# Will this change to a Trainium2 kernel pass its check?

The kernel runs 3 model parts in a row (falcon, hunyuan, whisper) on the 8 cores of one Trainium2 chip. It is written with Tile and Bass and kept as a source tree under src/, which a build step joins into one file. The check builds it, runs it in the instruction-level simulator with the race detector on, and compares the outputs with a reference. The source before the change passes.

## The change

~~~diff
--- a/src/hunyuan/ffn.py
+++ b/src/hunyuan/ffn.py
@@ -41,7 +41,7 @@
             env.nc.vector.tensor_tensor(t, ps, self.gate[0:n, c], ALU.mult)
             env.nc.vector.tensor_tensor(self.y[:, c], t, self.x[0:n, c], ALU.add)
         gens = [sums.run(self.pieces, m0, count, slice(0, n), close, banks, sum_banks, stream, early) for m0, count in chunks]
-        return gens[0] if len(gens) == 1 else ffn.lagged(gens, len(recv_at))
+        return gens[0] if len(gens) == 1 else ffn.lagged(gens, len(recv_at) - 1)
 ALL_CHUNKS = ((0, D // 128),)
 assert NEXT + MORE == 96 and CHUNKS
 
--- a/src/hunyuan/stages.py
+++ b/src/hunyuan/stages.py
@@ -189,17 +189,17 @@
         part.y = self.y_next = env.tile("h_y_next", [NEXT, D], BF, self.map.hand.start)
         self.y_more = env.tile("h_y_more", [MORE, D], BF, self.xb_at)
         self.more = Part(env, "h_more", MORE, self.x_more, self.gates[1], self.y_more)
-        with self.more.opened(self.map.more.again()) as send:
-            send(self.more_t)
-        env.fill(8.0)
+        env.fill(5.5)
         run(part.up(self.b_up, 1, span, (0, 1, 2)))
         down = part.down(self.late_rows[2], ALL_CHUNKS, span.sub(MH * 4 * NEXT * 8), span, (0, 1, 2), (3, 4, 5), early=True)
         run(until_sent(down))
-        env.fill(6.0)
-        env.filler.add(self.feed_more(self.map.more_hid.again()))
+        env.fill(5.5)
         with env.exchange.open(x) as ex:
             run(down)
             ex.gather(self.y_next[:, 0:x.shape[1]], "R p f -> S (R p) f")
+        with self.more.opened(self.map.more.again()) as send:
+            send(self.more_t)
+        return self.feed_more(self.map.more_hid.again())
     def feed_more(self, span):
         env = self.env
         yield from self.more.up(self.b_up, 2, span, (6, 7), last=True)
--- a/src/sbuf_map.py
+++ b/src/sbuf_map.py
@@ -35,7 +35,7 @@
         self.next = at(p0, 10752, "rows for the next layer")
         self.more = at(p0 + 10752, HALL, "the other rows, gathered")
         self.more_hid = at(self.audio.end, 2560 + 8192, "hidden of the other rows")
-        self.small3 = at(self.keep.start, 8192 + 5760, "third layer's small tiles")
+        self.small3 = at(self.keep.start + 1024, 8192 + 5760, "third layer's small tiles")
         self.rows3 = at(self.mem.start, quarter, "third layer's rows")
         self.temp3 = self.tail
 
--- a/src/schedule.py
+++ b/src/schedule.py
@@ -49,10 +49,9 @@
     hunyuan.norm3()
     x_at = sbuf_map.hand.start + D * 2
     x = env.tile("w_x", [WT, WD], BF, x_at)
-    hunyuan.feed_next(x[:])
-    env.fill(4.0)
+    more = hunyuan.feed_next(x[:])
     def close():
         env.filler.finish()
         hunyuan.store()
-    whisper.run(x, x_at, falcon.store, close)
+    whisper.run(x, x_at, more, falcon.store, close)
 
--- a/src/whisper/stages.py
+++ b/src/whisper/stages.py
@@ -34,7 +34,7 @@
         env.nc.vector.tensor_copy(b_ck[:, 0:2], two["b"])
         env.nc.vector.tensor_copy(b_ck[:, 2:3], one["b"])
         yield from cross_kv.run(env, self.mems, self.b_cv, b_ck[:], self.k_t, self.v, self.mem_at, self.map.frames_t, banks)
-    def run(self, x, y_at, quiet, close):
+    def run(self, x, y_at, more, quiet, close):
         env, ins, nc, cols = self.env, self.env.ins, self.env.nc, self.cols
         keep, span, temp = self.map.small3.again(), self.map.rows3.again(), self.map.temp3
         x1 = env.tile("w_x1", [T, D], F32, keep)
@@ -46,8 +46,10 @@
         mix = env.tile("w_mix", [T, HEADS, E], BF, keep)
         h = env.tile("w_h", [128, KD, T], BF, keep)
         nc.gpsimd.memset(v[:], 1.0)
+        norm_turn(env, h, x, EPS, cols["g_a"], cols["b_a"], temp.again(), "w_n", (4, 5), 9.0)
+        env.filler.finish()
         cross_kv.swap(env, self.k_t, self.v)
-        norm_turn(env, h, x, EPS, cols["g_a"], cols["b_a"], temp.again(), "w_n", (4, 5), 6.0)
+        env.filler.add(more)
         names = ["w_wqkv0", f"w_wqkv{KD // 2}"]
         ps = self_attn.project(env, h, [env.stream.take(n) for n in names], bias, 3, (0, 1, 2))
         env.stream.done(*names)
~~~

## Review

The diff moves small3 by 1024 bytes in src/sbuf_map.py and reorders the more rows around the third layer. From the whole map: which regions lie at keep.start, audio.end and mem.start, and how much room has small3 before its neighbour?

~~~text
$ cat -n src/sbuf_map.py | sed -n '1,70p'
1	from src.common.arena import Span
2	from src.falcon.ffn import RECVS, SENDS, SLOT
3	TOTAL = 212736
4	CONST, RING, HAND, KEEP = 2560, 57 * 1024, 5632, 27 * 1024
5	SMALL, ATT = 10 * 1024, 25088
6	HALL = 16896
7	X1 = 8192
8	class SbufMap:
9	    def __init__(self):
10	        span = Span(0, TOTAL, "sbuf")
11	        self.const, self.ring = span.sub(CONST, "constants"), span.sub(RING, "ring")
12	        self.hand = span.sub(HAND, "hand-over")
13	        self.keep = span.sub(KEEP, "kept")
14	        self.work = work = span.sub(span.left, "work")
15	        w, rest = work.start, work.start + SMALL + ATT
16	        assert ATT == HALL + X1
17	        def at(start, size, name):
18	            assert start + size <= work.end, name
19	            return Span(start, size, name)
20	        self.hall = at(w + SMALL, HALL, "h of all tokens")
21	        self.late_x = at(rest, 16384, "x1, xb and rows")
22	        p0 = rest + 16384
23	        quarter = (SENDS + RECVS) * SLOT // 4
24	        self.exps = at(p0, quarter, "P of head 0"), at(p0 + 2 * quarter, quarter, "P of head 1")
25	        self.pads = at(p0 + quarter, quarter, "self attention")
26	        self.mem = at(p0 + 3 * quarter, quarter, "audio frames")
27	        self.qkv = at(p0 + 4 * quarter, 14592, "q, k, v and mix")
28	        self.b_down = at(self.qkv.end, 3072, "row of w_down")
29	        self.tail = at(work.end - 12288, 12288, "rows and first norm")
30	        self.cross = at(p0, 3 * quarter, "cross attention")
31	        assert self.b_down.end <= self.tail.start
32	        self.audio = at(w, SMALL + HALL - 2560, "cross keys and values")
33	        self.audio_w = at(w + SMALL + HALL, 8192, "w_ck"), at(work.end - 8192, 8192, "w_cv")
34	        self.frames_t = self.audio.end, self.qkv.start + 11008
35	        self.next = at(p0, 10752, "rows for the next layer")
36	        self.more = at(p0 + 10752, HALL, "the other rows, gathered")
37	        self.more_hid = at(self.audio.end, 2560 + 8192, "hidden of the other rows")
38	        self.small3 = at(self.keep.start, 8192 + 5760, "third layer's small tiles")
39	        self.rows3 = at(self.mem.start, quarter, "third layer's rows")
40	        self.temp3 = self.tail
~~~

The map puts keep at 66560 to 94208, work from 94208, p0 at 145920, more at 156672 to 173568, more_hid at 118784 to 129536, and small3 inside keep. rows3 starts at mem.start, which depends on the unread quarter. Following the hunk in src/hunyuan/stages.py: which tiles feed the more rows, where do they lie, and what follows feed_more?

~~~text
$ cat -n src/hunyuan/stages.py | sed -n '150,229p'
150	            att.sums(g, 4, 5)
151	            upto = (g + 1) * N4 // 128
152	            turn_all(env, mix_t[:, done:upto, :], flat[:, 128 * done:], OWN, 128, upto - done, (4,))
153	            done = upto
154	        def take(n, ps):
155	            at, width = BLOCKS3[n]
156	            c = slice(at, at + width)
157	            nc.vector.tensor_tensor(self.x1[:, c], ps, self.x1[:, c], ALU.add)
158	            nc.vector.bn_stats(self.stats[:, n, :], self.x1[:, c])
159	        names = [f"h_wco{k}" for k in range(KD)]
160	        cross.output(env, mix_t, lambda k: env.stream.take(names[k])[:, 0, :], b_co, names, take, (0, 1, 2))
161	    def norm3(self):
162	        env, nc, span = self.env, self.env.nc, Span(self.map.qkv.start + 8448, 6144)
163	        temp = Span(self.map.cross.start + 12288, 6144)
164	        self.next_t = env.tile("h_next_t", [128, KD, NEXT], BF, span)
165	        self.more_t = env.tile("h_more_t", [128, KD, MORE], BF, span)
166	        self.x_more = env.tile("h_x_more", [MORE, D], F32, self.map.late_x.start + D * 6)
167	        mv, inv = env.tile("h_n3_mv", [OWN, 2], F32, temp), env.tile("h_n3_inv", [OWN, 1], F32, temp)
168	        xn = env.tile("h_n3_xn", [OWN, D], BF, temp)
169	        nc.vector.bn_aggr(mv[:], self.stats[:])
170	        inv_sqrt(env, inv[:], mv[:, 1:2], EPS, temp, "h_n3")
171	        normalize(env, xn[:], self.x1[:], mv[:, 0:1], inv[:])
172	        env.fill(5.0)
173	        parts = [env.bank("h_n3_ps", [128, 6, OWN], BF, b) for b in (4, 5)]
174	        for k in range(KD):
175	            nc.tensor.transpose(parts[k // 6][:, k % 6, :], xn[:, 128 * k:128 * k + 128], env.consts.ident[0:OWN, 0:OWN])
176	        def modulate_part(dst, t0, n):
177	            for k in range(KD):
178	                c = slice(k, k + 1)
179	                env.evac.affine(dst[:, k, :], parts[k // 6][:, k % 6, t0:t0 + n], self.mod[4][:, c], self.mod[3][:, c])
180	        self.part = Part(env, "h_next", NEXT, self.x1, self.gates[1])
181	        with self.part.opened(self.map.next.again()) as send:
182	            modulate_part(self.next_t, 0, NEXT)
183	            send(self.next_t)
184	        modulate_part(self.more_t, NEXT, MORE)
185	        nc.gpsimd.dma_start(out=self.x_more[:], in_=self.x1[NEXT:OWN, :])
186	    def feed_next(self, x):
187	        env, part, span = self.env, self.part, self.map.next.again()
188	        span.take(part.bytes)
189	        part.y = self.y_next = env.tile("h_y_next", [NEXT, D], BF, self.map.hand.start)
190	        self.y_more = env.tile("h_y_more", [MORE, D], BF, self.xb_at)
191	        self.more = Part(env, "h_more", MORE, self.x_more, self.gates[1], self.y_more)
192	        with self.more.opened(self.map.more.again()) as send:
193	            send(self.more_t)
194	        env.fill(8.0)
195	        run(part.up(self.b_up, 1, span, (0, 1, 2)))
196	        down = part.down(self.late_rows[2], ALL_CHUNKS, span.sub(MH * 4 * NEXT * 8), span, (0, 1, 2), (3, 4, 5), early=True)
197	        run(until_sent(down))
198	        env.fill(6.0)
199	        env.filler.add(self.feed_more(self.map.more_hid.again()))
200	        with env.exchange.open(x) as ex:
201	            run(down)
202	            ex.gather(self.y_next[:, 0:x.shape[1]], "R p f -> S (R p) f")
203	    def feed_more(self, span):
204	        env = self.env
205	        yield from self.more.up(self.b_up, 2, span, (6, 7), last=True)
206	        yield from self.more.down(self.late_rows[2], CHUNKS, self.map.next.again(), span, (6, 7), (6, 7), "late")
207	        env.stream.done(*[f"h_wdn{m}" for m in range(0, MH, 2)])
208	        self.every = env.nc.dram_tensor("hunyuan_every", [8, OWN, D], BF, addr_space="Shared")
209	        env.exchange.run([(self.every[:, 0:NEXT, :], self.y_next[:], {"repeat": "R p f -> S R p f"}),
210	                          (self.every[:, NEXT:OWN, :], self.y_more[:], {"repeat": "R p f -> S R p f"})], "late")
211	    def store(self):
212	        for block in BLOCKS[0:2]:
213	            dst, src = rows_in_order(self.every, *block, D)(self.env.outs[1])
214	            self.env.nc.sync.dma_start(out=dst, in_=src)
~~~

The read showed more_t behind next_t in the span at qkv.start + 8448, x_more at late_x.start + 6D, and feed_more using map.next again for down and banks 6 and 7. The send of more_t now comes after ex.gather. Following the call more.opened: from where is Part imported, and how does Hunyuan place its tiles in keep?

~~~text
$ cat -n src/hunyuan/stages.py | sed -n '1,78p'
1	from contextlib import contextmanager
2	from src.common.arena import Span
3	from src.common.ffn import until_sent
4	from src.common.norms import inv_sqrt, norm_turn, normalize
5	from src.common.order import merge, run
6	from src.common.owners import BLOCKS, MORE, NEXT, rows_in_order
7	from src.common.turn import turn_all
8	from src.common.types import ALU, BF, F32
9	from src.common.vectors import Columns, row, rows_of
10	from src.hunyuan import cross, cross_kv, modulate, plan, qkv
11	from src.hunyuan.config import (BLOCKS3, CHUNKS, D, E, EPS, HEADS, KD, M_ROW, MEM, MH, MINE, N4, OWN, ROOT, SCALE, T,
12	                                TILES, V_W)
13	from src.hunyuan.ffn import ALL_CHUNKS, Part
14	from src.hunyuan.self_attn import SelfAttention
15	class Hunyuan:
16	    def __init__(self, env, sbuf_map):
17	        self.env, self.map = env, sbuf_map
18	        keep = sbuf_map.keep.again()
19	        self.small = keep.sub(1024)
20	        self.keep = keep.sub(keep.left)
21	    def fetch(self, temp):
22	        env, ins = self.env, self.env.ins
23	        w_mod, w_ckv = plan.loads_before(ins)
24	        env.stream.side(w_ckv, temp)
25	        self.text = cross_kv.inputs(env, temp)
26	        self.cond = modulate.inputs(env, temp)
27	        self.w_up0 = plan.up_loads(ins)[0]
28	        self.vec = (Columns(env, "h_gain", [(n, ins[f"hunyuan_g_{n}"], E) for n in ("qn", "kn", "cqn", "ckn")], self.small),
29	                    Columns(env, "h_bup", [("b", ins["hunyuan_b_up"], 128)], self.small))
30	        env.stream.side(w_mod, self.keep.start)
31	    def before(self, temp, banks):
32	        env, keep = self.env, self.keep
33	        span = temp.sub(6 * 1024)
34	        temp = temp.sub(temp.left)
35	        self.k_all = env.tile("h_k_all", [128, 8, MINE, MEM], BF, keep)
36	        self.v_all = env.tile("h_v_all", [128, 8, 2, MINE, V_W], BF, keep)
37	        g = self.vec[0].turn(self.small, banks[0])
38	        for n in g:
39	            env.nc.vector.tensor_scalar_mul(g[n], g[n], ROOT * (SCALE if "q" in n else 1.0))
40	        self.gain = {n: v[0:E, :] for n, v in g.items()}
41	        self.b_up = self.vec[1].turn(self.small, banks[1])["b"]
42	        yield 0.1
43	        silu = modulate.condition(env, self.cond[0], span, banks[0])
44	        self.finish_kv = yield from cross_kv.run(env, *self.text, self.gain["ckn"], self.k_all, self.v_all, temp, banks)
45	        every = yield from modulate.compute(env, silu, self.cond[1], span, banks)
46	        self.mod_at = every, keep.sub(keep.left), span
47	    def send_before(self):
48	        every, span, temp = self.mod_at
49	        raw, self.gates = modulate.fetch(self.env, every, span, temp)
50	        self.finish_kv()
51	        self.mod_at = raw, span
52	    def modulation(self, bank):
53	        self.mod = modulate.columns(self.env, *self.mod_at, bank)
54	    def attention_input(self, x):
55	        env, ins, temp = self.env, self.env.ins, self.map.tail.again()
56	        self.x = x
57	        self.rows = rows_of(env, "h_bqkv", [ins[f"hunyuan_b_{n}"] for n in "qkv"], temp), row(env, "h_bo", ins["hunyuan_b_o"], temp)
58	        mine = env.tile("h_ht", [128, KD, OWN], BF, temp)
59	        self.h = env.tile("h_hall", [128, KD, T], BF, self.map.hall.start)
60	        @contextmanager
61	        def opened():
62	            with env.exchange.open(self.h[:].rearrange("p k (r t) -> p k r t", t=OWN)) as ex:
63	                yield lambda: ex.gather(mine[:], "R p k t -> S p k R t")
64	        norm_turn(env, mine, x, EPS, self.mod[1], self.mod[0], temp, "h_n1", (0, 1), 6.0, opened)
65	        env.stream.hold(self.h[:])
66	    def projections(self, between):
67	        env, nc, span = self.env, self.env.nc, self.map.qkv.again()
68	        q, k = (env.tile(n, [128, MINE, T], BF, span) for n in ("h_q", "h_k"))
69	        v = env.tile("h_v", [128, TILES, MINE, V_W], BF, span)
70	        self.mix = env.tile("h_mix", [OWN, 8, MINE, E], BF, span)
71	        nc.gpsimd.memset(q[64:128, :, :], 0.0)
72	        nc.gpsimd.memset(k[64:128, :, :], 0.0)
73	        nc.gpsimd.memset(k[M_ROW:M_ROW + 2, :, :], 1.0)
74	        nc.gpsimd.memset(v[:, :, :, E:V_W], 1.0)
75	        project = qkv.Project(env, self.h, self.rows[0], (self.gain["qn"], self.gain["kn"]), q, k, v, self.map.exps)
76	        ps = project.multiply(0, (0, 1, 2, 3), 4)
77	        for pair in range(qkv.PAIRS):
78	            n = project.norm(pair, ps)
~~~

The map and the hunk left open what fills keep and what runs in the window where the more rows now wait. Following whisper.run from the hunk in src/whisper/stages.py: which tiles does it allocate in small3 and rows3, in what order, and with which banks?

~~~text
$ cat -n src/whisper/stages.py | sed -n '1,80p'
1	from src.common.arena import Span
2	from src.common.norms import norm_turn
3	from src.common.types import BF, F32
4	from src.common.vectors import Columns, row, rows_of
5	from src.whisper import cross, cross_kv, ffn, plan, self_attn, wide
6	from src.whisper.config import D, E, EPS, G, HALF, HEADS, KD, R_TILES, SCALE, T, V_W
7	class Whisper:
8	    def __init__(self, env, sbuf_map):
9	        self.env, self.map = env, sbuf_map
10	    def make_room(self):
11	        env = self.env
12	        self.keep = self.map.audio.again()
13	        self.k_t = env.tile("w_ck_t", [128, 2, HEADS, HALF], BF, self.keep)
14	        self.v = env.tile("w_cv", [128, R_TILES, HEADS, V_W], BF, self.keep)
15	    def fetch_vectors(self):
16	        env, ins, temp = self.env, self.env.ins, Span(self.map.hand.start + 4096, 1536)
17	        vec = [(n, ins[f"whisper_{n}"], 128) for n in ("g_a", "b_a", "g_c", "b_c", "g_m", "b_m")]
18	        cb = ins["whisper_b_ck"]
19	        self.vec = [Columns(env, "w_vec", vec, temp), Columns(env, "w_bck2", [("b", cb[0:256], 128)], temp),
20	                    Columns(env, "w_bck1", [("b", cb[256:G], 64)], temp)]
21	        self.b_cv = row(env, "w_bcv", ins["whisper_b_cv"], temp)
22	    def fetch(self):
23	        for load, span in zip(plan.loads_before(self.env.ins), self.map.audio_w):
24	            self.env.stream.side(load, span.start)
25	        mem = self.map.mem.start
26	        self.mem_at, self.mems = (mem, mem + 2560, mem + 5120), {}
27	        for j in range(3):
28	            cross_kv.fetch(self.env, self.mems, j, self.mem_at)
29	        cross_kv.constant_rows(self.env, self.k_t)
30	    def before(self, banks):
31	        env = self.env
32	        self.cols, two, one = (v.turn(self.keep, banks[0]) for v in self.vec)
33	        b_ck = env.tile("w_bck", [128, 3], F32, self.keep)
34	        env.nc.vector.tensor_copy(b_ck[:, 0:2], two["b"])
35	        env.nc.vector.tensor_copy(b_ck[:, 2:3], one["b"])
36	        yield from cross_kv.run(env, self.mems, self.b_cv, b_ck[:], self.k_t, self.v, self.mem_at, self.map.frames_t, banks)
37	    def run(self, x, y_at, quiet, close):
38	        env, ins, nc, cols = self.env, self.env.ins, self.env.nc, self.cols
39	        keep, span, temp = self.map.small3.again(), self.map.rows3.again(), self.map.temp3
40	        x1 = env.tile("w_x1", [T, D], F32, keep)
41	        b_cq, b_up, b_down = (row(env, f"w_b{n}", ins[f"whisper_b_{n}"], keep) for n in ("cq", "up", "down"))
42	        bias = rows_of(env, "w_bqkv", [ins[f"whisper_b_{n}"] for n in "qkv"], span)
43	        b_o, b_co = (row(env, f"w_b{n}", ins[f"whisper_b_{n}"], span) for n in ("o", "co"))
44	        q_t, k_t = (env.tile(n, [128, HEADS, T], BF, keep) for n in ("w_q", "w_k"))
45	        v = env.tile("w_v", [T, HEADS, V_W], BF, keep)
46	        mix = env.tile("w_mix", [T, HEADS, E], BF, keep)
47	        h = env.tile("w_h", [128, KD, T], BF, keep)
48	        nc.gpsimd.memset(v[:], 1.0)
49	        cross_kv.swap(env, self.k_t, self.v)
50	        norm_turn(env, h, x, EPS, cols["g_a"], cols["b_a"], temp.again(), "w_n", (4, 5), 6.0)
51	        names = ["w_wqkv0", f"w_wqkv{KD // 2}"]
52	        ps = self_attn.project(env, h, [env.stream.take(n) for n in names], bias, 3, (0, 1, 2))
53	        env.stream.done(*names)
54	        t = temp.again()
55	        self_attn.to_rows(env, q_t, ps[0], SCALE, t, 3)
56	        self_attn.to_rows(env, k_t, ps[1], 1.0, t, 4)
57	        env.evac.copy(v[:, :, 0:E], ps[2][:].rearrange("p (h e) -> p h e", h=HEADS))
58	        env.fill(0.5)
59	        self_attn.attend(env, q_t, k_t, v, mix, t, (5, 3, 4))
60	        t = temp.again()
61	        every = wide.gather_mix(env, mix, t, 4)
62	        env.fill(6.0)
63	        wide.project(env, "o", every, b_o, x, x1, t, 0)
64	        norm_turn(env, h, x1[:], EPS, cols["g_c"], cols["b_c"], temp.again(), "w_n", (4, 5), 11.0)
65	        t = temp.again()
66	        q_t = env.tile("w_cq", [128, HEADS, T], BF, t)
67	        nc.gpsimd.memset(q_t[E:128, :, :], 0.0)
68	        ps = self_attn.project(env, h, [env.stream.take("w_wcq")], b_cq, 1, (0,))
69	        env.stream.done("w_wcq")
70	        env.fill(1.0)
71	        self_attn.to_rows(env, q_t, ps[0], SCALE, t, 4)
72	        env.fill(1.0)
73	        quiet()
74	        cross.attend(env, q_t, self.k_t, self.v, mix, t, (0, 2), 4, (0, 1), 5)
75	        t = temp.again()
76	        every = wide.gather_mix(env, mix, t, 4)
77	        env.fill(6.0)
78	        wide.project(env, "co", every, b_co, x1, x1, t, 0)
79	        norm_turn(env, h, x1[:], EPS, cols["g_m"], cols["b_m"], temp.again(), "w_n", (4, 5), 11.0)
80	        close()
~~~

Both reads together: b_up is turned into small, the first 1024 bytes of keep, and more.up reads it later now; the gates come out of the same keep region, which small3's new end (keep.start + 14976) reaches towards. Whisper puts x1 and biases there. How do condition, compute and the start of fetch in src/hunyuan/modulate.py place their tiles, and with which sizes?

~~~text
$ grep -rnE . src/hunyuan/modulate.py
1:from src.common.types import ACTF, ALU, BF, F32
2:from src.common.vectors import add_row, row
3:from src.hunyuan.config import D, KD, OWN
4:WIDTH = 6 * D // 8
5:PART = WIDTH // 3
6:def inputs(env, temp):
7:    cond = env.tile("h_cond", [KD, 128], BF, temp)
8:    env.stream.load(cond[:], env.ins["hunyuan_cond"][0, :].rearrange("(k p) -> k p", p=128))
9:    return cond, row(env, "h_bmod", env.ins["hunyuan_b_mod"], temp)
10:def condition(env, cond, temp, bank):
11:    nc = env.nc
12:    ps = env.bank("h_cond_ps", [128, KD], BF, bank)
13:    nc.tensor.transpose(ps[:], cond[:], env.consts.ident[0:KD, 0:KD])
14:    c = env.tile("h_cond_col", [128, KD], F32, temp)
15:    th = env.tile("h_tanh", [128, KD], F32, temp)
16:    s = env.tile("h_silu", [128, KD], BF, temp)
17:    nc.vector.tensor_copy(c[:], ps[:])
18:    nc.scalar.activation(th[:], c[:], ACTF.Tanh, scale=0.5)
19:    nc.vector.scalar_tensor_tensor(th[:], th[:], 1.0, c[:], ALU.add, ALU.mult)
20:    nc.vector.tensor_scalar_mul(s[:], th[:], 0.5)
21:    return s
22:def compute(env, s, bias, temp, banks):
23:    nc = env.nc
24:    out = env.tile("h_mod_row", [1, WIDTH], F32, temp)
25:    w = env.stream.take("h_wmod")
26:    for n in range(3):
27:        c = slice(PART * n, PART * n + PART)
28:        ps = env.bank("h_mod_ps", [1, PART], F32, banks[n % len(banks)])
29:        add_row(env, ps[:], bias[:, c], 1)
30:        for k in range(KD):
31:            nc.tensor.matmul(ps[:], s[:, k:k + 1], w[:, k, c], start=False, stop=k == KD - 1)
32:        env.evac.copy(out[:, c], ps[:])
33:        yield 2.2
34:    mine = nc.dram_tensor("h_mod_mine", [WIDTH], F32)
35:    every = nc.dram_tensor("h_mod_all", [6 * D], F32)
36:    nc.gpsimd.dma_start(out=mine[:].unsqueeze(0), in_=out[:])
37:    env.exchange.gather(every[:], mine[:], "R e -> S (R e)", "side")
38:    return every
39:def fetch(env, every, span, temp):
40:    raw = env.tile("h_mod_raw", [6 * KD, 128], F32, temp)
(56 lines in all)
~~~

Part, named in the hunk of src/hunyuan/stages.py, was imported but not yet seen, and its lag count changes from len(recv_at) to one less. How many receive slots and generators are there, and from where do gate, y and the hidden rows come?

~~~text
$ cat -n src/hunyuan/ffn.py | sed -n '1,50p'
1	from contextlib import contextmanager
2	from src.common import ffn
3	from src.common.owners import MORE, NEXT
4	from src.common.types import ALU, BF, F32
5	from src.hunyuan.config import CHUNKS, D, KD, MH
6	class Part:
7	    def __init__(self, env, name, n, x, gate, y=None):
8	        self.env, self.name, self.n, self.x, self.gate, self.y = env, name, n, x, gate, y
9	        self.bytes = 8 * KD * n * 2
10	    @contextmanager
11	    def opened(self, span, stream=None):
12	        env, self.span = self.env, span
13	        self.h = env.tile(self.name + "_hall", [128, 8, KD, self.n], BF, span.start)
14	        with env.exchange.open(self.h[:].rearrange("p r k t -> p r (k t)"), stream=stream) as ex:
15	            yield lambda mine: ex.gather(mine[:].rearrange("p k t -> p (k t)"))
16	    def up(self, bias, groups, span, banks, last=False):
17	        env, n = self.env, 8 // groups
18	        self.hid = env.tile(self.name + "_hid", [128, MH, 8 * self.n], BF, span)
19	        cores = [slice(n * g, n * g + n) for g in range(groups)]
20	        hids = [self.hid[:, :, c.start * self.n:c.stop * self.n] for c in cores]
21	        self.pieces = [(hid, lambda send, j, c=c: send[:, c, j, :], lambda ps: ps.rearrange("p (r t) -> p r t", t=self.n))
22	                       for c, hid in zip(cores, hids)]
23	        for m in range(MH):
24	            w = env.stream.take(f"h_wup{m // 3 * 3}")
25	            for g in range(groups):
26	                us, _ = ffn.up(env, lambda k: w[:, k, 128 * (m % 3):128 * (m % 3) + 128], KD, self.h, cores[g], m, hids[g],
27	                                       bias[:, m:m + 1], banks[(m * groups + g) % len(banks)])
28	                yield us
29	            if last and m % 3 == 2:
30	                env.stream.done(f"h_wup{m - 2}")
31	    def down(self, bias, chunks, recvs, span, banks, sum_banks, stream=None, early=False):
32	        env, n = self.env, self.n
33	        size, sends = max(c for _, c in chunks) * n * 8 * 2, self.span.again() if len(chunks) > 1 else span
34	        send_at = [sends.take(size) for _ in chunks]
35	        recv_at = [recvs.take(size) for _ in range(recvs.left // size)]
36	        sums = ffn.Sums(env, lambda m, c: env.stream.take(f"h_wdn{m // 2 * 2}")[:, m % 2, c], MH, bias, send_at, recv_at)
37	        temp = env.tile(self.name + "_yt", [n, 512], F32, span)
38	        sums.few = span if len(chunks) == 1 else None
39	        def close(ps, c):
40	            t = temp[:, 0:c.stop - c.start]
41	            env.nc.vector.tensor_tensor(t, ps, self.gate[0:n, c], ALU.mult)
42	            env.nc.vector.tensor_tensor(self.y[:, c], t, self.x[0:n, c], ALU.add)
43	        gens = [sums.run(self.pieces, m0, count, slice(0, n), close, banks, sum_banks, stream, early) for m0, count in chunks]
44	        return gens[0] if len(gens) == 1 else ffn.lagged(gens, len(recv_at))
45	ALL_CHUNKS = ((0, D // 128),)
46	assert NEXT + MORE == 96 and CHUNKS
~~~

The printed part of src/hunyuan/modulate.py stops inside fetch, so the place of the gates is still open; the recv list takes recvs.left // size slots. Which constants in src/hunyuan/config.py set MH, CHUNKS, MINE, MEM and V_W?

~~~text
$ grep -rnE '^((    )*(def|class|assert|while|for|with|yield|if|return).*|[A-Z_0-9, ]+=.*)$' src/hunyuan/config.py
2:T, D, HID = 768, 1408, 6144
3:OWN, TILES = OWN2, 6
4:HEADS, E = 16, 88
5:MINE = 2
6:KD, MH = D // 128, HID // 8 // 128
7:MEM, MEM_D = 256, 1024
8:KM = MEM_D // 128
9:EPS = 1e-6
10:SCALE = 0.106600358
11:ROOT = float(E) ** 0.5
12:N4 = D // 4
13:BLOCKS3 = ((0, 512), (512, 512), (1024, 384))
14:CHUNKS = ((0, 3), (3, 3), (6, 3), (9, 2))
15:M_ROW = 96
16:V_W = E + 2
~~~

The hunk in src/hunyuan/ffn.py passes the generators of Sums.run to ffn.lagged, both from src/common/ffn.py. How does Sums.run take its recv slots, and how does one come to be used twice?

~~~text
$ cat -n src/common/ffn.py | sed -n '1,80p'
1	from contextlib import nullcontext
2	from src.common.order import pe_us
3	from src.common.types import ACTF, BF, F32
4	from src.common.vectors import add_row
5	SENT = 0.0
6	def up(env, weight, kd, h, cores, m, hid, bias, bank):
7	    nc, t = env.nc, h.shape[3]
8	    n = cores.stop - cores.start
9	    ps = env.bank("up_ps", [128, n, t], F32, bank)
10	    for k in range(kd):
11	        nc.tensor.matmul(ps[:], weight(k), h[:, cores, k, :], start=k == 0, stop=k == kd - 1)
12	    last = nc.scalar.activation(hid[:, m, :], ps[:].rearrange("p r t -> p (r t)"), ACTF.Gelu_apprx_tanh, bias=bias)
13	    return pe_us(kd * n * t), last
14	def down(env, weight, mh, hid, bank):
15	    ps = env.bank("dn_ps", [128, hid.shape[2]], F32, bank)
16	    for m in range(mh):
17	        env.nc.tensor.matmul(ps[:], weight(m), hid[:, m, :], start=m == 0, stop=m == mh - 1)
18	    return ps
19	def total(env, recv, bias, rows, bank):
20	    nc, count, n = env.nc, recv.shape[2], rows.stop - rows.start
21	    ps = env.bank("sum_ps", [128, 128 * count], F32, bank)
22	    add_row(env, ps[rows, :], bias, n)
23	    for j in range(count):
24	        for r in range(8):
25	            nc.tensor.matmul(ps[rows, 128 * j:128 * j + 128], recv[:, r, j, :], env.consts.ident[:],
26	                             start=False, stop=j == count - 1 and r == 7)
27	    return ps[rows, :]
28	def total_few(env, recv, bias, n, span, banks):
29	    nc, count = env.nc, recv.shape[2]
30	    ps = env.bank("few_ps", [128, count, n], F32, banks[0])
31	    for r in range(8):
32	        nc.tensor.matmul(ps[:], env.consts.ident[:], recv[:, r, :, :], start=r == 0, stop=r == 7)
33	    sums = env.tile("few_sums", [128, count, n], F32, span)
34	    nc.vector.tensor_copy(sums[:], ps[:])
35	    blocks = []
36	    for i, j0 in enumerate(range(0, count, 4)):
37	        k = min(4, count - j0)
38	        out = env.bank("few_out", [n, 128 * k], F32, banks[i])
39	        add_row(env, out[:], bias[:, 128 * j0:128 * (j0 + k)], n)
40	        for j in range(k):
41	            nc.tensor.matmul(out[:, 128 * j:128 * j + 128], sums[:, j0 + j, :], env.consts.ident32[:], start=False, stop=j == k - 1)
42	        blocks.append(out[:])
43	    return blocks
44	class Sums:
45	    def __init__(self, env, weight, mh, bias, send_at, recv_at):
46	        self.env, self.weight, self.mh, self.bias = env, weight, mh, bias
47	        self.send_at, self.recv_at, self.n, self.few = send_at, recv_at, 0, None
48	    def run(self, pieces, m0, count, rows, close, banks, sum_banks, stream=None, early=False):
49	        env, t, n = self.env, rows.stop - rows.start, 0
50	        send = env.tile("send", [128, 8, count, t], BF, self.send_at[self.n % len(self.send_at)])
51	        recv = env.tile("recv", [128, 8, count, t], BF, self.recv_at[self.n % len(self.recv_at)])
52	        flat = "p r j t -> p r (j t)"
53	        to = recv[:].rearrange(flat)
54	        self.n += 1
55	        with env.exchange.open(to, stream=stream) if early else nullcontext() as ex:
56	            for j in range(count):
57	                c = slice(128 * (m0 + j), 128 * (m0 + j) + 128)
58	                for hid, place, view in pieces:
59	                    ps = down(env, lambda m: self.weight(m, c), self.mh, hid, banks[n % len(banks)])
60	                    n += 1
61	                    env.evac.copy(place(send, j), view(ps[:]))
62	                    yield pe_us(self.mh * hid.shape[2])
63	            if early:
64	                ex.all_to_all(send[:].rearrange(flat))
65	        if not early:
66	            env.exchange.all_to_all(to, send[:].rearrange(flat), stream=stream)
67	        yield SENT
68	        if t < 32 and count > 8:
69	            for i, ps in enumerate(total_few(env, recv, self.bias, t, self.few, sum_banks)):
70	                close(ps, slice(128 * (m0 + 4 * i), 128 * (m0 + min(count, 4 * i + 4))))
71	            yield 3.0
72	            return
73	        for j in range(0, count, 4):
74	            k = min(4, count - j)
75	            c = slice(128 * (m0 + j), 128 * (m0 + j + k))
76	            close(total(env, recv[:, :, j:j + k, :], self.bias[:, c], rows, sum_banks[(j // 4) % len(sum_banks)]), c)
77	            yield pe_us(8 * k * 128)
78	def until_sent(gen):
79	    for us in gen:
80	        if us == SENT:
~~~

The sends of more.opened and of the late sums, seen in src/hunyuan/stages.py, all go through env.exchange. Which classes and methods stand in src/common, and where is the filler defined?

~~~text
$ grep -rnE '^ *(class|def) ' src/common
src/common/turn.py:2:def turn_rows(env, out, x, p0, n, width, count, bank, only=None):
src/common/turn.py:8:def turn_all(env, out, x, rows, width, count, banks, scale=None):
src/common/owners.py:4:def owner_major(tokens_view, first, n):
src/common/owners.py:6:def rows_in_order(dram, row, n, first, width):
src/common/arena.py:5:def bytes_of(shape, dtype):
src/common/arena.py:7:class Span:
src/common/arena.py:8:    def __init__(self, start, size, name="span"):
src/common/arena.py:10:    def take(self, size):
src/common/arena.py:15:    def sub(self, size, name=None):
src/common/arena.py:17:    def again(self):
src/common/arena.py:19:    def again_from(self):
src/common/arena.py:22:    def left(self):
src/common/arena.py:24:class Arena:
src/common/arena.py:25:    def __init__(self, sbuf, psum):
src/common/arena.py:27:    def tile(self, name, shape, dtype, at):
src/common/arena.py:31:    def bank(self, name, shape, dtype, bank):
src/common/stream.py:3:class Load:
src/common/stream.py:4:    def __init__(self, name, shape, parts):
src/common/stream.py:7:def rows(name, w, first, count, p=128):
src/common/stream.py:11:def side_by_side(name, ws, chunks, first=0):
src/common/stream.py:18:def columns(name, w, first, width, chunks):
src/common/stream.py:21:class Stream:
src/common/stream.py:22:    def __init__(self, env, span):
src/common/stream.py:26:    def plan(self, loads):
src/common/stream.py:28:    def _room(self, size):
src/common/stream.py:32:    def pump(self, last=None):
src/common/stream.py:41:    def _start(self, load, at):
src/common/stream.py:48:    def load(self, tile, src):
src/common/stream.py:50:    def small(self, tile, src):
src/common/stream.py:52:    def first(self, tile, src):
src/common/stream.py:54:    def side(self, load, at):
src/common/stream.py:56:    def hold(self, *aps):
src/common/stream.py:59:    def take(self, name):
src/common/stream.py:62:    def done(self, *names, last=None):
src/common/order.py:5:def run(gen):
src/common/order.py:8:def merge(main, other, ahead=0):
src/common/order.py:17:class Fill:
src/common/order.py:18:    def __init__(self, env):
src/common/order.py:20:    def add(self, gen):
src/common/order.py:22:    def fill(self, us):
(98 lines in all)
~~~

config gives k_all 8*2*256*2 = 8192 and v_all 8*2*2*90*2 = 5760 bytes: small3 shifted lies exactly on them, clear of small. rows3 starts at mem.start, where src/whisper/stages.py keeps the frames for cross_kv.run, and whisper.run fills rows3 before filler.finish. What do Fill.add, fill and finish do with a generator still pending?

~~~text
$ grep -rnE . src/common/order.py
1:from collections import deque
2:from concourse import mybir
3:from src.common.types import F32
4:WARM_US, WARM_BANK = 0.133, 7
5:def run(gen):
6:    for _ in gen:
7:        pass
8:def merge(main, other, ahead=0):
9:    gens = [other] * ahead + [main]
10:    for g in gens:
11:        next(g, None)
12:    live = [main, other]
13:    while live:
14:        for g in list(live):
15:            if next(g, live) is live:
16:                live.remove(g)
17:class Fill:
18:    def __init__(self, env):
19:        self.env, self.queue = env, deque()
20:    def add(self, gen):
21:        self.queue.append(gen)
22:    def fill(self, us):
23:        while self.queue and us > 0:
24:            took = next(self.queue[0], None)
25:            if took is None:
26:                self.queue.popleft()
27:            else:
28:                us -= took
29:        self.warm(us)
30:    def warm(self, us):
31:        n = int(us / WARM_US)
32:        if n > 0:
33:            ps, zeros = self.env.bank("warm_ps", [128, 256], F32, WARM_BANK), self.env.consts.idle
34:            for _ in range(n):
35:                self.env.nc.tensor.matmul(ps[:], zeros[:, 0:128], zeros, start=True, stop=True)
36:    def finish(self, count=None):
37:        for _ in range(len(self.queue) if count is None else count):
38:            run(self.queue.popleft())
39:def behind(env, inst, other):
40:    env.tc.add_manual_dep(getattr(inst, "ins", inst), other.ins.name, mybir.DependencyInfo(mybir.DependencyClass.Sync, mybir.DependencyReason.DATA), reason="order")
(42 lines in all)
~~~

The diff moves the filler.add of the more rows behind the first whisper norm and adds a filler.finish ahead of cross_kv.swap. From the hunk in src/schedule.py: which generators are added to the filler there, in which order, and where are they finished?

~~~text
$ cat -n src/schedule.py | sed -n '1,60p'
1	from src.common.arena import Arena
2	from src.common.consts import Consts
3	from src.common.env import Env
4	from src.common.evac import Evac
5	from src.common.exchange import Exchange
6	from src.common.order import Fill
7	from src.common.pipeline import Pipeline
8	from src.common.stream import Stream
9	from src.common.types import BF, ENG
10	from src.falcon import plan as falcon_plan
11	from src.falcon.stages import Falcon
12	from src.hunyuan import plan as hunyuan_plan
13	from src.hunyuan.config import D, OWN
14	from src.hunyuan.stages import Hunyuan
15	from src.sbuf_map import SbufMap
16	from src.whisper import plan as whisper_plan
17	from src.whisper.config import D as WD, T as WT
18	from src.whisper.stages import Whisper
19	def run(tc, ins, outs):
20	    pools = tc.sbuf_pool(name="sbuf", bufs=1), tc.psum_pool(name="psum", bufs=1)
21	    with pools[0] as sbuf, pools[1] as psum, tc.manual_schedule(engines={ENG.SP, ENG.PE, ENG.Pool}):
22	        env, sbuf_map = Env(tc, ins, outs, Arena(sbuf, psum)), SbufMap()
23	        env.consts = Consts(env, sbuf_map.const)
24	        env.exchange, env.evac, env.filler = Exchange(env), Evac(env), Fill(env)
25	        env.stream, env.pipeline = Stream(env, sbuf_map.ring), Pipeline(env)
26	        ffn = falcon_plan.ffn_loads(ins)
27	        env.stream.plan(falcon_plan.qkv_loads(ins) + falcon_plan.out_loads(ins) + ffn[:3] + ffn[4:-1])
28	        env.stream.plan(hunyuan_plan.loads(ins) + whisper_plan.loads(ins))
29	        layers(env, sbuf_map)
30	def layers(env, sbuf_map):
31	    falcon, hunyuan, whisper = Falcon(env, sbuf_map), Hunyuan(env, sbuf_map), Whisper(env, sbuf_map)
32	    falcon.projections()
33	    falcon.attention(hunyuan.fetch)
34	    env.filler.add(hunyuan.before(sbuf_map.hall.again(), (6, 7)))
35	    falcon.output()
36	    falcon.send()
37	    def send_before():
38	        env.filler.finish()
39	        hunyuan.send_before()
40	    falcon.up({1: send_before, 3: lambda: hunyuan.modulation(6)})
41	    falcon.down_first(sbuf_map.hand.again())
42	    whisper.fetch_vectors()
43	    hunyuan.attention_input(falcon.y[0:OWN, 0:D])
44	    env.filler.finish()
45	    hunyuan.projections(falcon.sum_columns)
46	    env.filler.add(falcon.close())
47	    hunyuan.attention(whisper)
48	    hunyuan.cross_attention()
49	    hunyuan.norm3()
50	    x_at = sbuf_map.hand.start + D * 2
51	    x = env.tile("w_x", [WT, WD], BF, x_at)
52	    hunyuan.feed_next(x[:])
53	    env.fill(4.0)
54	    def close():
55	        env.filler.finish()
56	        hunyuan.store()
57	    whisper.run(x, x_at, falcon.store, close)
~~~

whisper.before hands its frames and banks to cross_kv.run, as src/whisper/stages.py showed. Where does src/whisper/cross_kv.py read each frame tile at mem.start, mem.start + 2560 and mem.start + 5120, and until which piece of the generator are those tiles live?

~~~text
$ cat -n src/whisper/cross_kv.py | sed -n '1,80p'
1	from src.common.turn import turn_all
2	from src.common.types import BF, F32
3	from src.common.vectors import add_row
4	from src.whisper.config import CHUNKS, D, E, G, HALF, HEADS, KD, R_TILES, V_W
5	def constant_rows(env, k_t):
6	    c, n = env.consts, 2 * HEADS * HALF
7	    flat = k_t[:].rearrange("p s h r -> p (s h r)")
8	    zeros = c.idle[E:128, :].unsqueeze(1).broadcast_to([128 - E, n // 256, 256])
9	    env.stream.load(flat[E:128, :].rearrange("p (a b) -> p a b", b=256), zeros)
10	    ones = c.ones[E:E + 2, :].unsqueeze(1).broadcast_to([2, n // 128, 128])
11	    env.stream.load(flat[E:E + 2, :].rearrange("p (a b) -> p a b", b=128), ones)
12	def fetch(env, mems, j, mem_at):
13	    if j < R_TILES // 2:
14	        mems[j] = env.tile("w_mem", [128, D], BF, mem_at[j % len(mem_at)])
15	        env.stream.load(mems[j][:], env.ins["whisper_mem"][128 * j:128 * j + 128, :])
16	def run(env, mems, b_cv, b_ck, k_t, v, mem_at, mem_t_at, banks):
17	    nc, tiles = env.nc, R_TILES // 2
18	    nc.gpsimd.memset(v[:, :, :, E:V_W], 1.0)
19	    w_ck, w_cv = env.stream.take("w_wck"), env.stream.take("w_wcv")
20	    turned = {}
21	    def turn(j, part):
22	        if j < tiles:
23	            if not part:
24	                turned[j] = env.tile("w_mem_t", [128, KD, 128], BF, mem_t_at[j % 2])
25	            k = slice(5 * part, 5 * part + 5)
26	            turn_all(env, turned[j][:, k, :], mems[j][:, 640 * part:], 128, 128, 5, banks[0:1])
27	            if part:
28	                fetch(env, mems, j + len(mem_at), mem_at)
29	    turn(0, 0)
30	    yield 0.4
31	    turn(0, 1)
32	    yield 0.4
33	    for j in range(tiles):
34	        mem_t, cols = turned[j], slice(128 * j, 128 * j + 128)
35	        ps = env.bank("w_cv_ps", [128, G], F32, banks[1])
36	        add_row(env, ps[:], b_cv[:], 128)
37	        for k in range(KD):
38	            nc.tensor.matmul(ps[:], mem_t[:, k, :], w_cv[:, k, :], start=False, stop=k == KD - 1)
39	        env.evac.copy(v[:, j, :, 0:E], ps[:].rearrange("p (h e) -> p h e", h=HEADS))
40	        yield 2.0
41	        for c, (at, width) in enumerate(CHUNKS):
42	            ps = env.bank("w_ck_ps", [128, 128], F32, banks[c % 2])
43	            for k in range(KD):
44	                nc.tensor.matmul(ps[0:width, :], w_ck[:, k, at:at + width], mem_t[:, k, :], start=k == 0, stop=k == KD - 1)
45	            for i in range(width // E):
46	                p = slice(E * i, E * i + E)
47	                env.evac.affine(k_t[0:E, 0, at // E + i, cols], ps[p, :], 1.0, b_ck[p, c:c + 1])
48	            yield 0.9
49	            if c == 1:
50	                turn(j + 1, 0)
51	                yield 0.4
52	        turn(j + 1, 1)
53	        yield 0.4
54	def swap(env, k_t, v):
55	    half = R_TILES // 2
56	    k, frames = k_t[0:E, :, :, :].rearrange("p s h r -> p s (h r)"), "p j h e -> p (j h e)"
57	    env.exchange.swap_pair([(k[:, 1, :], k[:, 0, :]), (v[:, half:, :, :].rearrange(frames), v[:, 0:half, :, :].rearrange(frames))], "pair")
~~~

The lines showed that Fill is a first-in first-out queue, that finish drains it, and that cross_kv.run last reads a frame at the end of round tiles - 2, in turn(j + 1, 1). They did not show how much of it is pending when rows3 is filled, nor the ring's room rule. Will the check accept the later more rows?

## Verdict

1. The change sends more_t after the gather of y_next, adds feed_more after the first whisper norm, shifts small3 by 1024 bytes and lowers the lag by one.
2. Risk that weighs most: b_up lies in small, the first 1024 bytes of keep (hunyuan/stages.py:18-19, 41), and more.up reads it (line 205), now later beside whisper's writes of x1. The old small3 started on it. The new one covers keep + 1024 to keep + 14976, exactly k_all (8*2*256*2 = 8192) and v_all (8*2*2*90*2 = 5760). Closed for b_up; the gates are likely taken behind v_all, though the end of modulate.fetch was not printed.
3. more_t and x_more have their own addresses in norm3; more_hid ends at 129536, where late_x starts. The hall of the more rows against rows3 is as before, but quarter was not read.
4. Lag: the slots in recv_at stay the same and likely fewer are in flight. The body of lagged was not read, so this is open but light.
5. swap needs the finished cross keys. Old code relied on fill; finish now drains the queue before it. But rows3 is filled before finish, over the frame slots; the last round reads no frame (cross_kv.py:26, 52). How much is pending was not seen: open.
6. Ring: h_wup is now released later beside whisper's weights; stream.py was not read: open.
7. No open hazard was seen to fire, so the kernel likely passes.

Forecast: passes.

## The check

~~~text
tile_stack_falcon_hunyuan_whisper.py: 47 modules, 2041 lines
Relative error of output 0 in the simulator: 4.585e-03
Relative error of output 1 in the simulator: 4.955e-03
Relative error of output 2 in the simulator: 6.580e-03
1 passed
~~~

## What the pass rests on

The changed kernel passed; the safety likely rests on small3 starting at keep.start + 1024, clear of b_up in src/hunyuan/stages.py:19 and 41. small3 gives w_x1 its address through env.tile. How does src/common/arena.py create a tile at a fixed address, and what does it keep of an earlier tensor there?

~~~text
$ cat -n src/common/arena.py | sed -n '1,45p'
1	from math import prod
2	from src.common.types import size_of
3	ALIGN = 32
4	BANK = 2048
5	def bytes_of(shape, dtype):
6	    return prod(shape[1:]) * size_of(dtype)
7	class Span:
8	    def __init__(self, start, size, name="span"):
9	        self.start, self.end, self.at, self.name = start, start + size, start, name
10	    def take(self, size):
11	        at = self.at
12	        self.at += -(-size // ALIGN) * ALIGN
13	        assert self.at <= self.end, f"{self.name}: {self.at - self.end} bytes too many"
14	        return at
15	    def sub(self, size, name=None):
16	        return Span(self.take(size), size, name or self.name)
17	    def again(self):
18	        return Span(self.start, self.end - self.start, self.name)
19	    def again_from(self):
20	        return Span(self.at, self.end - self.at, self.name)
21	    @property
22	    def left(self):
23	        return self.end - self.at
24	class Arena:
25	    def __init__(self, sbuf, psum):
26	        self.sbuf, self.psum = sbuf, psum
27	    def tile(self, name, shape, dtype, at):
28	        if isinstance(at, Span):
29	            at = at.take(bytes_of(shape, dtype))
30	        return self.sbuf.tile(list(shape), dtype, name=name, offset=at)
31	    def bank(self, name, shape, dtype, bank):
32	        return self.psum.tile(list(shape), dtype, name=name, offset=bank * BANK)
~~~

The first write to w_x1 decides whether b_up would be lost in time: src/whisper/stages.py passes x1 to wide.project after fills of 0.5 and 6.0. Where does src/whisper/wide.py write its output, and does it fill the engine with more-row work before that?

~~~text
$ grep -rnE . src/whisper/wide.py
1:from src.common.types import ALU, BF, F32
2:from src.common.vectors import add_row
3:from src.whisper.config import CHUNKS, SLICE, T
4:def gather_mix(env, mix, span, bank):
5:    nc, n = env.nc, len(CHUNKS)
6:    mine = env.tile("w_mix_t", [128, n, T], BF, span)
7:    every = env.tile("w_mix_all", [128, 8, n, T], BF, span)
8:    flat = mix[:].rearrange("p h e -> p (h e)")
9:    ps = env.bank("turn_ps", [128, n, T], BF, bank)
10:    nc.vector.memset(mine[64:128, n - 1, :], 0.0)
11:    with env.exchange.open(every[:].rearrange("p r c t -> p r (c t)")) as ex:
12:        for c, (at, width) in enumerate(CHUNKS):
13:            nc.tensor.transpose(ps[0:width, c, :], flat[:, at:at + width], env.consts.ident[0:T, 0:T])
14:            env.evac.copy(mine[0:width, c, :], ps[0:width, c, :])
15:        ex.gather(mine[:].rearrange("p c t -> p (c t)"))
16:    return every
17:def project(env, name, every, bias, x, out, span, bank):
18:    nc, last = env.nc, len(CHUNKS) - 1
19:    w = env.stream.take(f"w_w{name}")
20:    mine, gathered = env.tile("w_y", [T, SLICE], BF, span), env.tile("w_y_all", [T, 8, SLICE], BF, span)
21:    with env.exchange.open(gathered[:]) as ex:
22:        ps = env.bank("w_y_ps", [T, SLICE], F32, bank)
23:        add_row(env, ps[:], bias[:], T)
24:        for g in range(4):
25:            for c, (_, width) in enumerate(CHUNKS):
26:                nc.tensor.matmul(ps[:], every[0:width, 2 * g, c, :], w[0:width, g, c, :], start=False, stop=g == 3 and c == last)
27:        env.stream.done(f"w_w{name}")
28:        env.evac.copy(mine[:], ps[:])
29:        ex.gather(mine[:])
30:    nc.vector.tensor_tensor(out[:], gathered[:].rearrange("p s c -> p (s c)"), x[:], ALU.add)
~~~

The moment at which more.up ends depends on how much filler work is issued before x1 is written. Which fill calls and amounts stand in src/whisper, on which the issued share of the twelve up steps depends?

~~~text
$ grep -rnE 'fill\(|pe_us|filler|^(T|D|T, D|NEXT|MORE|HEADS).*=' src
src/hunyuan/stages.py:83:                env.fill(3.0)
src/hunyuan/stages.py:87:                env.fill(2.0)
src/hunyuan/stages.py:101:        env.fill(1.5)
src/hunyuan/stages.py:103:        env.fill(1.0)
src/hunyuan/stages.py:108:        env.fill(0.5)
src/hunyuan/stages.py:110:        env.filler.finish()
src/hunyuan/stages.py:113:        env.filler.warm(4.5)
src/hunyuan/stages.py:127:        env.filler.add(whisper.before((6, 7)))
src/hunyuan/stages.py:140:            env.filler.warm(1.0)
src/hunyuan/stages.py:149:            env.fill(1.5)
src/hunyuan/stages.py:172:        env.fill(5.0)
src/hunyuan/stages.py:192:        env.fill(5.5)
src/hunyuan/stages.py:196:        env.fill(5.5)
src/hunyuan/cross.py:29:        env.fill(2.5)
src/hunyuan/config.py:2:T, D, HID = 768, 1408, 6144
src/hunyuan/config.py:4:HEADS, E = 16, 88
src/sbuf_map.py:3:TOTAL = 212736
src/whisper/stages.py:50:        env.filler.finish()
src/whisper/stages.py:52:        env.filler.add(more)
src/whisper/stages.py:60:        env.fill(0.5)
src/whisper/stages.py:64:        env.fill(6.0)
src/whisper/stages.py:72:        env.fill(1.0)
src/whisper/stages.py:74:        env.fill(1.0)
src/whisper/stages.py:79:        env.fill(6.0)
src/whisper/cross.py:18:            env.fill(1.0)
src/whisper/cross.py:26:    env.fill(1.0)
src/whisper/config.py:1:T, D, HID = 96, 1280, 5120
src/whisper/config.py:2:HEADS, E = 5, 64
src/whisper/ffn.py:19:    env.fill(1.0)
src/whisper/ffn.py:32:    env.fill(5.0)
src/schedule.py:24:        env.exchange, env.evac, env.filler = Exchange(env), Evac(env), Fill(env)
src/schedule.py:34:    env.filler.add(hunyuan.before(sbuf_map.hall.again(), (6, 7)))
src/schedule.py:38:        env.filler.finish()
src/schedule.py:44:    env.filler.finish()
src/schedule.py:46:    env.filler.add(falcon.close())
src/schedule.py:54:        env.filler.finish()
src/common/owners.py:1:NEXT, MORE, REST = 12, 84, 32
src/common/order.py:22:    def fill(self, us):
src/common/order.py:41:def pe_us(columns, matmuls=0):
src/common/env.py:5:        self.consts = self.stream = self.exchange = self.evac = self.filler = self.pipeline = None
(60 lines in all)
~~~

w_x1 is 1280 * 4 = 5120 bytes per partition; fills of only 0.5 and 6.0 in the read lines precede wide.project, whose line 30 writes x1, besides any in the norm and attend. What does lib/concourse/tile.py say of a read of an older tile after an overlapping one was written: a wait on its last reader, or a bad read?

~~~text
$ grep -rnE '(overlap|last (use|read|access)|potentially conflicting|waiting for tile|tile slot)' lib/concourse/tile.py
(library or docs, not printed)
~~~

The grep on lib/concourse/tile.py did not settle whether a late reader waits or reads foreign bytes. What happens when small3 starts at keep.start again, so that x1 lies over the first 1024 bytes with b_up while feed_more is issued late?

small3 at keep.start + 1024 keeps w_x1 off hunyuan's small tiles, among them b_up (src/hunyuan/stages.py:19, 41). The new order adds feed_more only after the first whisper norm, so more.up likely still has steps to issue when wide.project writes x1 (src/whisper/wide.py:30). With small3 back at keep.start those steps should take their bias from bytes of w_x1, which the simulator should report as a bad read of another tensor's bytes.

~~~diff
--- a/src/sbuf_map.py
+++ b/src/sbuf_map.py
@@ -35,7 +35,7 @@
         self.next = at(p0, 10752, "rows for the next layer")
         self.more = at(p0 + 10752, HALL, "the other rows, gathered")
         self.more_hid = at(self.audio.end, 2560 + 8192, "hidden of the other rows")
-        self.small3 = at(self.keep.start + 1024, 8192 + 5760, "third layer's small tiles")
+        self.small3 = at(self.keep.start, 8192 + 5760, "third layer's small tiles")
         self.rows3 = at(self.mem.start, quarter, "third layer's rows")
         self.temp3 = self.tail
 
~~~

Bad read: the check should stop with b_up's tile read by the late more.up where w_x1, or a tile beside it, was last written, as potentially conflicting bytes; a refusal by Tile's scheduler is the less likely outcome.

~~~text
tile_stack_falcon_hunyuan_whisper.py: 47 modules, 2041 lines
E   concourse.bass_interp.DeadlockException: Deadlock detected!
E   Tile w_wdn_6650 (needed by I-7886, InstRemoteWaitInc from src/common/stream.py:45) is waiting for a slot of tag 'offset=44800 bytes=12800 bufs=1 align_bytes=32' of pool 'sbuf' (bufs=1); live tiles on the bytes of that tag's free slots: w_wcq_5413.
E   Tile w_x1_5898 (needed by I-6513, InstTensorTensor from src/whisper/wide.py:30) is waiting for a slot of tag 'offset=66560 bytes=5120 bufs=1 align_bytes=32' of pool 'sbuf' (bufs=1); live tiles on the bytes of that tag's free slots: h_bup_col_2105.
E   If tiles on the same bytes must be live at the same time, give one of them other bytes, for example with offset= or a larger ring window.
Core 0 deadlocked waiting for tile slot w_wdn_6650 (space=SB, bytes=1638400, tag=Some("offset=44800 bytes=12800 bufs=1 align_bytes=32_sbuf_95")) in I-7886
Core 0 deadlocked waiting for tile slot w_x1_5898 (space=SB, bytes=655360, tag=Some("offset=66560 bytes=5120 bufs=1 align_bytes=32_sbuf_95")) in I-6513
(cores stuck: [0]; every core's waits and its program are in check.log)
1 failed
~~~

## Why

In src/sbuf_map.py the change starts small3 at keep.start + 1024, so w_x1 lies beyond hunyuan's small span, which holds h_bup_col. Moving only that start back, with feed_more still added after the first whisper norm, gave a deadlock of Tile's scheduler at the build: w_x1, needed at src/whisper/wide.py:30, waited for offset 66560 while h_bup_col, which more.up reads, was live. The runs do not isolate the new finish, the lag or the send order.

The try's forecast slipped in expecting more.up to read bytes of w_x1: the write of w_x1 waited for its slot, and the 8 cores never ran.

With feed_more added before whisper.run, small3 at keep.start held; with it added after the first whisper norm, that start failed and keep.start + 1024 held.

Read before the verdict: src/sbuf_map.py:1-70, src/hunyuan/stages.py:150-229, src/hunyuan/stages.py:1-78, src/whisper/stages.py:1-80, src/hunyuan/ffn.py:1-50, src/common/ffn.py:1-80, src/schedule.py:1-60, src/whisper/cross_kv.py:1-80.
